# Will this change to a Trainium2 kernel pass its check?

The kernel runs 3 model parts in a row (gptneo, difft, gpt2xl) on the 8 cores of one Trainium2 chip. It is written with Tile and Bass and kept as a source tree under src/, which a build step joins into one file. The check builds it, runs it in the instruction-level simulator with the race detector on, and compares the outputs with a reference. The source before the change passes.

## The change

~~~diff
--- a/src/difft/config.py
+++ b/src/difft/config.py
@@ -9,13 +9,13 @@
     return OWN * len(CHUNKS[c])
 def first_slot(c):
     return OWN if c == "a" else 0
-_AT = {"a": dict(rd0="d.fa", h01="g.db", o1="d.fa", dn1="d.qb", mid1="d.fa", h0="g.ub", qkv="g.ub", att="g.db", o="g.db", mid="g.db", up="d.fa", dn="d.fa", fin="d.qb", out="d.ub", out1="end"),
+_AT = {"a": dict(rd0="d.fa", h01="g.db", o1="d.fa", dn1="d.qb", mid1="d.fa", h0="g.ub", qkv="g.ub", att="g.db", o="g.db", mid="g.db", up="d.fa", dn="d.fa", fin="d.qb", out="x.a", out1="end"),
        "b": dict(rd0="d.ub", h01="d.qb", o1="x.a", dn1="x.f", mid1="d.ub", h0="d.fa", qkv="d.qb", att="d.qb", o="d.ab", mid="x.a", up="d.ub", dn="d.db", fin="x.f", out="end", out1="end")}
 def _per_chunk(name, size, first, last):
     return {f"d.{name}.{c}": (size(c), _AT[c].get(first, first), _AT[c].get(last, last)) for c in CHUNKS}
 BUFFERS = {
-    "d.wqkv": (KD * 576 * 2, "g.ub", "d.qb"),
-    "d.wo": (2 * D * 2, "g.ub", "d.ab"),
+    "d.wqkv": (KD * 576 * 2, "g.fa", "d.qb"),
+    "d.wo": (2 * D * 2, "g.fa", "d.ab"),
     "d.wgu": (KD * 2 * HID * 2, "g.ub", "d.ub"),
     "d.wdn": (KF * D * 2, "g.ub", "d.db"),
     "d.cols": (24 * 4, "g.qa", "x.a"),
--- a/src/gpt2xl/config.py
+++ b/src/gpt2xl/config.py
@@ -14,9 +14,9 @@
     "x.cols": (91 * 4, "g.qa", "end"),
     "x.cols.rows": (256, "load", "g.qa"),
     "x.mask": (4, "load", "x.a"),
-    "x.raw": (B * 512, "g.db", "d.fa"),
-    "x.kT": (2 * B * PITCH * 2, "d.fa", "x.a"),
-    "x.v": (B * 256 * 2, "d.qb", "x.a"),
+    "x.raw": (B * 512, "g.db", "d.qb"),
+    "x.kT": (2 * B * PITCH * 2, "d.qb", "x.a"),
+    "x.v": (B * 256 * 2, "d.ab", "x.a"),
     "x.qz": (6 * ZPITCH * 2, "d.qb", "x.a"),
     "x.x3": (SLOTS * 2, "d.qb", "x.a"),
     "x.hs": (SLOTS * 2, "d.qb", "x.a"),
@@ -37,6 +37,7 @@
     "x.rd": (8 * SLOTS * 2, "d.db", "end"),
     "x.y": (SLOTS * 2, "end", "end"),
     "x.rows": (D * 2, "end", "end"),
+    "x.all": (8 * D * 2, "end", "end"),
 }
 EXCHANGES = {
     "x.h0": ("tokens", "x.hs", "x.h", KD, OWN, 1),
--- a/src/gpt2xl/ffn.py
+++ b/src/gpt2xl/ffn.py
@@ -1,7 +1,9 @@
+from src.common.evac import evac
 from src.common.matmul import weights_still
 from src.common.norm import blocks
+from src.common.transpose import turn
 from src.common.types import ACTF, BF16
-from src.gpt2xl.config import B, D, HID, KD, KF, OWN
+from src.gpt2xl.config import B, D, HID, KD, KF, OWN, OWNERS
 from src.gpt2xl.oproj import partial
 from src.gpt2xl.qkv import sequences
 def up(ctx):
@@ -17,7 +19,15 @@
     w, hid, rows = ctx.xw["dn"], ctx.arena["x.hid"], dict(blocks(HID))
     yield from partial(ctx, "x.d", range(KF), lambda k, d, n: w(k)[:, d * 128 : d * 128 + n], lambda k: hid[0 : rows[k], k, :])
 def finish(ctx):
-    y = ctx.arena.new("x.y", [128, KD, OWN], BF16)
+    a, nc, n = ctx.arena, ctx.nc, OWN
+    y, rows, every = a.new("x.y", [128, KD, n], BF16), a.new("x.rows", [n, D], BF16), a.new("x.all", [n, 8, D], BF16)
+    exchange = ctx.mesh.open("x.all", [every])
     yield from ctx.ex["x.d"].sums(y)
-    ctx.nc.vector.tensor_add(out=y[:], in0=y[:], in1=ctx.arena["x.x1"][:])
+    nc.vector.tensor_add(out=y[:], in0=y[:], in1=a["x.x1"][:])
+    for d0, d1 in ((0, 8), (8, 12)):
+        evac(ctx, rows[:, d0 * 128 : d1 * 128].rearrange("p (b r) -> p b r", r=128), turn(ctx, [y[:, d, :] for d in range(d0, d1)], 128, n))
+    evac(ctx, rows[:, 1536:D], turn(ctx, [y[0:64, 12, :]], 64, n)[:, 0, :])
+    exchange.gather(0, rows[:])
+    exchange.wait(nc.sync, 0)
+    nc.sync.dma_start(out=ctx.outs[2].rearrange("(r j) d -> j r d", j=n), in_=every[:, 0:OWNERS, :])
 
--- a/src/gpt2xl/load.py
+++ b/src/gpt2xl/load.py
@@ -43,9 +43,8 @@
         for pair in range(2):
             bank = turn(ctx, [raw[:, j, 2 * pair : 2 * pair + 2, :].rearrange("p h e -> p (h e)") for j in range(STAGE)], 128, 128)
             evac(ctx, kT[:, pair, n * STAGE : (n + 1) * STAGE, 0:PAST], bank, on="act")
-            yield True
+        yield True
 def values(ctx):
-    ctx.nc.vector.memset(ctx.arena.new("x.qz", [128, 2, 3, ZPITCH], BF16)[:], 0.0)
     ctx.xv = []
     for b in range(0, B, STAGE):
         ctx.xv.append(ctx.arena.piece("x.v", b * 512, [128, STAGE, 4, 64], BF16))
--- a/src/gpt2xl/qkv.py
+++ b/src/gpt2xl/qkv.py
@@ -1,7 +1,7 @@
 from src.common.matmul import weights_still
 from src.common.norm import blocks, mean_f32, mean_of, norm, spread
 from src.common.types import ALU, BF16, F32
-from src.gpt2xl.config import B, D, EPS, GROUP, KD, OWN, OWNERS, PAST, QKV, SCALE
+from src.gpt2xl.config import B, D, EPS, GROUP, KD, OWN, OWNERS, PAST, QKV, SCALE, ZPITCH
 def first_norm(ctx):
     a, nc, n = ctx.arena, ctx.nc, OWN
     x3, h = a.new("x.x3", [128, KD, n], BF16), ctx.ex["x.h0"]
@@ -21,7 +21,8 @@
 def qkv(ctx):
     a, nc = ctx.arena, ctx.nc
     qT, vT = a.new("x.qT", [128, 2, B], F32), a.new("x.vT", [128, 2, B], F32)
-    kT, qz = a["x.kT"], a["x.qz"]
+    kT, qz = a["x.kT"], a.new("x.qz", [128, 2, 3, ZPITCH], BF16)
+    nc.vector.memset(qz[:], 0.0)
     def done(m, bank):
         what, pair = m
         bias = ctx.x(f"b_{what}", pair)
--- a/src/gptneo/config.py
+++ b/src/gptneo/config.py
@@ -7,8 +7,8 @@
     return 128 * len(CHUNKS[c])
 def slots(c):
     return OWN * len(CHUNKS[c])
-_AT = {"a": dict(sum="g.fa", o1="g.ob", dn1="g.ub", qkv="g.qa", att="g.qb", o="g.qb", mid="g.qb", up="g.fa", dn="g.fa", fin="g.ub", out="d.ub", out1="end"),
-       "b": dict(sum="g.db", o1="g.fa", dn1="d.fa", qkv="g.qb", att="g.ob", o="g.ob", mid="g.fa", up="g.ub", dn="g.db", fin="d.fa", out="d.ub", out1="end")}
+_AT = {"a": dict(sum="g.fa", o1="g.ob", dn1="g.ub", qkv="g.qa", att="g.qb", o="g.qb", mid="g.qb", up="g.fa", dn="g.fa", fin="g.ub", out="x.a", out1="end"),
+       "b": dict(sum="g.db", o1="g.fa", dn1="d.fa", qkv="g.qb", att="g.ob", o="g.ob", mid="g.fa", up="g.ub", dn="g.db", fin="d.fa", out="x.a", out1="end")}
 def _per_chunk(name, size, first, last):
     return {f"g.{name}.{c}": (size(c), _AT[c].get(first, first), _AT[c].get(last, last)) for c in CHUNKS}
 BUFFERS = {
--- a/src/schedule.py
+++ b/src/schedule.py
@@ -27,56 +27,53 @@
 def g_qa(c):
     weave(g_qkv.qkv(c, "a"), (prepare(c), 4, 1))
 def g_qb(c):
-    weave(g_qkv.qkv(c, "b"), (chain(g_attn.attention(c, "a"), g_oproj.project(c, "a")), 1, 0.8), (g_oproj.middle(c, "a"), 12, 1))
+    weave(g_qkv.qkv(c, "b"), (chain(g_attn.attention(c, "a"), g_oproj.project(c, "a")), 1, 0.8))
 def g_ob(c):
     run(g_load.weights_down(c))
-    run(g_attn.attention(c, "b"), g_oproj.project(c, "b"))
+    weave(g_attn.attention(c, "b"), (g_oproj.middle(c, "a"), 1, 1.3))
+    run(g_oproj.project(c, "b"))
 def g_fa(c):
-    weave(chain(g_ffn.up(c, "a"), g_ffn.down(c, "a")), (g_oproj.middle(c, "b"), 8, 2.5), (g_finish.sums(c, "a"), 27, 4))
+    d_load.weights1(c)
+    weave(chain(g_ffn.up(c, "a"), g_ffn.down(c, "a")), (g_oproj.middle(c, "b"), 9, 2.5), (g_finish.sums(c, "a"), 27, 4))
 def g_ub(c):
-    c.stream.gate(c.ex["g.d.a"].exchange.got[3])
-    d_load.weights1(c)
+    weave(g_ffn.up(c, "b"), (g_finish.finish(c, "a"), 4, 1), (d_qkv.qkv(c, "a"), 11, 1.2))
+    c.stream.gate(c.ex["d.h0.a"].exchange.got[1])
     d_load.weights2(c)
-    weave(g_ffn.up(c, "b"), (g_finish.finish(c, "a"), 5, 1), (d_qkv.qkv(c, "a"), 13, 1.2))
 def g_db(c):
     x_load.raw_keys(c)
     weave(g_ffn.down(c, "b"), (chain(d_attn.attention(c, "a"), d_oproj.project(c, "a")), 1, 0.9), (d_oproj.middle(c, "a"), 13, 1), (g_finish.sums(c, "b"), 12, 3))
 def d_fa(c):
-    weave(chain(d_ffn.up(c, "a"), d_ffn.down(c, "a"), x_load.keys(c)), (g_finish.finish(c, "b"), 1, 3))
+    weave(chain(d_ffn.up(c, "a"), d_ffn.down(c, "a")), (g_finish.finish(c, "b"), 1, 2))
 def d_qb(c):
     c.stream.gate(c.ex["d.h0.b"].exchange.got[1])
     x_load.weights1(c)
+    main = chain(d_qkv.qkv(c, "b"), x_load.keys(c), x_qkv.qkv(c))
+    weave(main, (chain(d_finish.finish(c, "a"), x_qkv.first_norm(c)), 6, 1), (d_attn.attention(c, "b"), 5, 2))
+def d_ab(c):
     x_load.values(c)
-    c.x_att = x_attn.attention(c)
-    main = chain(d_qkv.qkv(c, "b"), x_qkv.qkv(c), part(c.x_att, 6))
-    weave(main, (chain(d_finish.finish(c, "a"), x_qkv.first_norm(c)), 6, 1), (d_attn.attention(c, "b"), 5, 2.2))
-def d_ab(c):
     run(d_oproj.project(c, "b"))
 def x_a(c):
-    weave(chain(c.x_att, x_oproj.project(c)), (d_oproj.middle(c, "b"), 2, 2))
+    c.out = [Output(c, 0, f"g.nat.{k}", g_config.slots(k), g_config.D) for k in "ab"] + [Output(c, 1, "d.nat.a", d_config.slots("a"), d_config.D)]
+    turns = [o.turn(c.arena[y], o.width) for o, y in zip(c.out, ("g.y.a", "g.y.b", "d.y.a"))]
+    weave(chain(x_attn.attention(c), x_oproj.project(c)), (d_oproj.middle(c, "b"), 4, 2), (chain(*turns), 1, 1))
 def d_ub(c):
+    c.out_sent = output.send(c, "first", c.out)
     c.stream.gate(c.ex["d.h1.b"].exchange.got[1])
     x_load.weights2(c)
     x_load.weights3(c)
-    c.out = [Output(c, 0, f"g.nat.{k}", g_config.slots(k), g_config.D) for k in "ab"] + [Output(c, 1, "d.nat.a", d_config.slots("a"), d_config.D)]
-    turns = [o.turn(c.arena[y], o.width) for o, y in zip(c.out, ("g.y.a", "g.y.b", "d.y.a"))]
-    weave(d_ffn.up(c, "b"), (x_oproj.middle(c), 3, 2), (chain(*turns), 2, 0.7))
-    c.out_sent = output.send(c, "first", c.out)
+    weave(d_ffn.up(c, "b"), (x_oproj.middle(c), 3, 2))
 def d_db(c):
-    run(d_ffn.down(c, "b"))
     tiles = [token_tiles(c, 0, g_config.CHUNKS[k], g_config.OWN) for k in "ab"] + [token_tiles(c, 1, d_config.CHUNKS["a"], d_config.OWN)]
     output.store(c, "first", c.out, c.out_sent, tiles)
+    run(d_ffn.down(c, "b"))
 def x_f(c):
     weave(chain(x_ffn.up(c), x_ffn.down(c)), (d_finish.finish(c, "b"), 8, 4))
 def end(c):
-    y1, y2 = Output(c, 1, "d.nat.b", d_config.slots("b"), d_config.D), Output(c, 2, "x.rows", x_config.OWN, x_config.D)
+    y1 = Output(c, 1, "d.nat.b", d_config.slots("b"), d_config.D)
     run(y1.turn(c.arena["d.y.b"], y1.width))
+    sent = output.send(c, "last", [y1])
     run(x_ffn.finish(c))
-    run(y2.turn(c.arena["x.y"], y2.width))
-    sent = output.send(c, "last", [y1, y2])
-    rows = c.outs[2].rearrange("(r j) d -> r j d", j=x_config.OWN)
-    last = [(slice(0, x_config.OWN), x_config.OWNERS, rows)]
-    output.store(c, "last", [y1, y2], sent, [token_tiles(c, 1, d_config.CHUNKS["b"], d_config.OWN), last])
+    output.store(c, "last", [y1], sent, [token_tiles(c, 1, d_config.CHUNKS["b"], d_config.OWN)])
 PHASES = [
     ("load", ("g.h0.a", "g.h0.b"), lambda c: start(c)),
     ("g.qa", (), lambda c: g_qa(c)),
~~~

## Review

The diff moves buffer lifetimes, moves work between and within phases in src/schedule.py and adds a gather on a new buffer x.all. From the schedule hunk: how are the phases, weave, gates and output steps laid out?

~~~text
$ cat -n src/schedule.py | sed -n '1,80p'
1	from src.common import consts, output
2	from src.common.order import chain, part, run, weave
3	from src.common.output import Output, token_tiles
4	from src.common.shared import open_exchange
5	from src.difft import attn as d_attn, config as d_config, ffn as d_ffn, finish as d_finish, load as d_load, oproj as d_oproj, qkv as d_qkv
6	from src.gpt2xl import attn as x_attn, config as x_config, ffn as x_ffn, load as x_load, oproj as x_oproj, qkv as x_qkv
7	from src.gptneo import attn as g_attn, config as g_config, ffn as g_ffn, finish as g_finish, load as g_load, oproj as g_oproj, qkv as g_qkv
8	def start(c):
9	    g_load.rows(c)
10	    consts.make(c)
11	    g_load.columns(c)
12	    g_qkv.layer_norm(c)
13	    run(g_load.weights1(c))
14	    g_load.more_columns(c)
15	    d_load.small(c)
16	    x_load.small(c)
17	    c.stream.gate(c.ex["g.h0.b"].exchange.got[1])
18	    run(g_load.weights2(c), g_load.weights_up(c))
19	def prepare(c):
20	    c.g.turn()
21	    yield True
22	    yield from g_load.residual(c)
23	    yield True
24	    d_load.work(c)
25	    yield True
26	    c.x.turn()
27	def g_qa(c):
28	    weave(g_qkv.qkv(c, "a"), (prepare(c), 4, 1))
29	def g_qb(c):
30	    weave(g_qkv.qkv(c, "b"), (chain(g_attn.attention(c, "a"), g_oproj.project(c, "a")), 1, 0.8), (g_oproj.middle(c, "a"), 12, 1))
31	def g_ob(c):
32	    run(g_load.weights_down(c))
33	    run(g_attn.attention(c, "b"), g_oproj.project(c, "b"))
34	def g_fa(c):
35	    weave(chain(g_ffn.up(c, "a"), g_ffn.down(c, "a")), (g_oproj.middle(c, "b"), 8, 2.5), (g_finish.sums(c, "a"), 27, 4))
36	def g_ub(c):
37	    c.stream.gate(c.ex["g.d.a"].exchange.got[3])
38	    d_load.weights1(c)
39	    d_load.weights2(c)
40	    weave(g_ffn.up(c, "b"), (g_finish.finish(c, "a"), 5, 1), (d_qkv.qkv(c, "a"), 13, 1.2))
41	def g_db(c):
42	    x_load.raw_keys(c)
43	    weave(g_ffn.down(c, "b"), (chain(d_attn.attention(c, "a"), d_oproj.project(c, "a")), 1, 0.9), (d_oproj.middle(c, "a"), 13, 1), (g_finish.sums(c, "b"), 12, 3))
44	def d_fa(c):
45	    weave(chain(d_ffn.up(c, "a"), d_ffn.down(c, "a"), x_load.keys(c)), (g_finish.finish(c, "b"), 1, 3))
46	def d_qb(c):
47	    c.stream.gate(c.ex["d.h0.b"].exchange.got[1])
48	    x_load.weights1(c)
49	    x_load.values(c)
50	    c.x_att = x_attn.attention(c)
51	    main = chain(d_qkv.qkv(c, "b"), x_qkv.qkv(c), part(c.x_att, 6))
52	    weave(main, (chain(d_finish.finish(c, "a"), x_qkv.first_norm(c)), 6, 1), (d_attn.attention(c, "b"), 5, 2.2))
53	def d_ab(c):
54	    run(d_oproj.project(c, "b"))
55	def x_a(c):
56	    weave(chain(c.x_att, x_oproj.project(c)), (d_oproj.middle(c, "b"), 2, 2))
57	def d_ub(c):
58	    c.stream.gate(c.ex["d.h1.b"].exchange.got[1])
59	    x_load.weights2(c)
60	    x_load.weights3(c)
61	    c.out = [Output(c, 0, f"g.nat.{k}", g_config.slots(k), g_config.D) for k in "ab"] + [Output(c, 1, "d.nat.a", d_config.slots("a"), d_config.D)]
62	    turns = [o.turn(c.arena[y], o.width) for o, y in zip(c.out, ("g.y.a", "g.y.b", "d.y.a"))]
63	    weave(d_ffn.up(c, "b"), (x_oproj.middle(c), 3, 2), (chain(*turns), 2, 0.7))
64	    c.out_sent = output.send(c, "first", c.out)
65	def d_db(c):
66	    run(d_ffn.down(c, "b"))
67	    tiles = [token_tiles(c, 0, g_config.CHUNKS[k], g_config.OWN) for k in "ab"] + [token_tiles(c, 1, d_config.CHUNKS["a"], d_config.OWN)]
68	    output.store(c, "first", c.out, c.out_sent, tiles)
69	def x_f(c):
70	    weave(chain(x_ffn.up(c), x_ffn.down(c)), (d_finish.finish(c, "b"), 8, 4))
71	def end(c):
72	    y1, y2 = Output(c, 1, "d.nat.b", d_config.slots("b"), d_config.D), Output(c, 2, "x.rows", x_config.OWN, x_config.D)
73	    run(y1.turn(c.arena["d.y.b"], y1.width))
74	    run(x_ffn.finish(c))
75	    run(y2.turn(c.arena["x.y"], y2.width))
76	    sent = output.send(c, "last", [y1, y2])
77	    rows = c.outs[2].rearrange("(r j) d -> r j d", j=x_config.OWN)
78	    last = [(slice(0, x_config.OWN), x_config.OWNERS, rows)]
79	    output.store(c, "last", [y1, y2], sent, [token_tiles(c, 1, d_config.CHUNKS["b"], d_config.OWN), last])
80	PHASES = [
~~~

Lines 30 to 33 show middle(c, "a") of gptneo woven in g_qb before; the diff moves it to g_ob, while the hunk of src/gptneo/config.py keeps mid="g.qb" for chunk a. Which buffers of that file begin or end at o or mid?

~~~text
$ cat -n src/gptneo/config.py | sed -n '1,75p'
1	T, D, HEADS, E, HID = 640, 2048, 2, 128, 1024
2	KD, KF = D // 128, HID // 128
3	EPS, SCALE = 1e-5, 0.0884
4	CHUNKS = {"a": (0, 1), "b": (2, 3, 4)}
5	OWN = 16
6	def tokens(c):
7	    return 128 * len(CHUNKS[c])
8	def slots(c):
9	    return OWN * len(CHUNKS[c])
10	_AT = {"a": dict(sum="g.fa", o1="g.ob", dn1="g.ub", qkv="g.qa", att="g.qb", o="g.qb", mid="g.qb", up="g.fa", dn="g.fa", fin="g.ub", out="d.ub", out1="end"),
11	       "b": dict(sum="g.db", o1="g.fa", dn1="d.fa", qkv="g.qb", att="g.ob", o="g.ob", mid="g.fa", up="g.ub", dn="g.db", fin="d.fa", out="d.ub", out1="end")}
12	def _per_chunk(name, size, first, last):
13	    return {f"g.{name}.{c}": (size(c), _AT[c].get(first, first), _AT[c].get(last, last)) for c in CHUNKS}
14	BUFFERS = {
15	    "g.wq": (KD * HEADS * E * 2, "load", "g.qb"),
16	    "g.wk": (KD * HEADS * E * 2, "load", "g.qb"),
17	    "g.wv": (KD * HEADS * E * 2, "load", "g.qb"),
18	    "g.wo": (HEADS * D * 2, "load", "g.ob"),
19	    "g.wup": (KD * HID * 2, "load", "g.ub"),
20	    "g.wdn": (KF * D * 2, "g.ob", "g.db"),
21	    "g.cols1": (32 * 4, "load", "load"),
22	    "g.cols1.rows": (256, "load", "load"),
23	    "g.cols.rows": (256, "load", "g.qa"),
24	    "g.cols": (72 * 4, "g.qa", "d.fa"),
25	    "g.kT": (HEADS * T * 2, "g.qa", "g.ob"),
26	    "g.v": (5 * HEADS * E * 2, "g.qa", "g.ob"),
27	    "g.xT": (KD * 80 * 4, "g.qa", "g.fa"),
28	    "g.xmean": (80 * 4, "g.qa", "g.fa"),
29	    "g.own": (D * 2, "load", "g.qa"),
30	    "g.xn": (D * 2, "load", "g.qa"),
31	    **_per_chunk("h0s", lambda c: KD * slots(c) * 2, "load", "g.qb"),
32	    **_per_chunk("h0", lambda c: KD * tokens(c) * 2, "load", "qkv"),
33	    **_per_chunk("qT", lambda c: HEADS * tokens(c) * 2, "qkv", "att"),
34	    **_per_chunk("mixT", lambda c: HEADS * tokens(c) * 2, "att", "o"),
35	    **_per_chunk("so", lambda c: KD * tokens(c) * 2, "o", "o1"),
36	    **_per_chunk("ro", lambda c: KD * tokens(c) * 2, "o", "mid"),
37	    **_per_chunk("yo", lambda c: KD * slots(c) * 2, "mid", "mid"),
38	    **_per_chunk("x1", lambda c: KD * slots(c) * 4, "mid", "fin"),
39	    **_per_chunk("hs", lambda c: KD * slots(c) * 2, "mid", "up"),
40	    **_per_chunk("hag", lambda c: KD * tokens(c) * 2, "mid", "up"),
41	    **_per_chunk("hid", lambda c: KF * tokens(c) * 2, "up", "dn"),
42	    **_per_chunk("sd", lambda c: KD * tokens(c) * 2, "dn", "dn1"),
43	    **_per_chunk("rd", lambda c: KD * tokens(c) * 2, "dn", "fin"),
44	    **_per_chunk("y", lambda c: KD * slots(c) * 2, "sum", "out"),
45	    **_per_chunk("nat", lambda c: D * 2, "out", "out1"),
46	}
47	EXCHANGES = {}
48	for _c in CHUNKS:
49	    EXCHANGES[f"g.h0.{_c}"] = ("tokens", f"g.h0s.{_c}", f"g.h0.{_c}", KD, slots(_c), 2)
50	    EXCHANGES[f"g.o.{_c}"] = ("sums", f"g.so.{_c}", f"g.ro.{_c}", KD, slots(_c), 2)
51	    EXCHANGES[f"g.h1.{_c}"] = ("tokens", f"g.hs.{_c}", f"g.hag.{_c}", KD, slots(_c), 2)
52	    EXCHANGES[f"g.d.{_c}"] = ("sums", f"g.sd.{_c}", f"g.rd.{_c}", KD, slots(_c), 4)
53	_ALL = ("core_a", "core_b", "hbm")
54	SHARDS = {
55	    **{f"gptneo_w_{n}": (None, _ALL) for n in ("q", "k", "v", "up")},
56	    "gptneo_w_o": (_ALL, None),
57	    "gptneo_w_down": (_ALL, None),
58	    "gptneo_b_up": (_ALL,),
59	}
~~~

Line 36 with line 10 ends g.ro.a in g.qb, and line 37 confines g.yo.a to g.qb; lines 38 to 40 merely start x1, hs and hag there. g.wdn starts in g.ob (line 20). From ctx.arena.new in the diff: does src/common/arena.py place, release or check by these phases?

~~~text
$ cat -n src/common/arena.py | sed -n '1,80p'
1	import random
2	from src.common.types import size_of
3	LINE = 64
4	def _place(names, spans):
5	    placed, offsets = [], {}
6	    for name in names:
7	        size, lo, hi = spans[name]
8	        spot = 0
9	        for start, end in sorted((o, o + n) for o, n, a, b in placed if a <= hi and lo <= b):
10	            if spot + size <= start:
11	                break
12	            spot = max(spot, end)
13	        placed.append((spot, size, lo, hi))
14	        offsets[name] = spot
15	    return offsets, max(o + n for o, n, _, _ in placed)
16	def pack(buffers, order, tries=60):
17	    at, spans = {s: n for n, s in enumerate(order)}, {}
18	    for name, (size, first, last) in buffers.items():
19	        spans[name] = (-(-size // LINE) * LINE, at[first], at[last])
20	        assert at[first] <= at[last], name
21	    need = max(sum(n for n, lo, hi in spans.values() if lo <= s <= hi) for s in range(len(order)))
22	    draw, names = random.Random(1), sorted(spans, key=lambda b: (-spans[b][0], b))
23	    best = _place(names, spans)
24	    for _ in range(tries):
25	        if best[1] > need:
26	            noise = {b: spans[b][0] * (spans[b][2] - spans[b][1] + 1) ** draw.uniform(0, 1) * draw.uniform(0.5, 1.5) for b in names}
27	            best = min(best, _place(sorted(names, key=lambda b: -noise[b]), spans), key=lambda r: r[1])
28	    return best
29	class Arena:
30	    def __init__(self, pool, buffers, order):
31	        self.pool, self.buffers, self.tiles = pool, buffers, {}
32	        self.offsets, self.used = pack(buffers, order)
33	    def new(self, name, shape, dtype):
34	        free = size_of(dtype)
35	        for n in shape[1:]:
36	            free *= n
37	        assert free <= self.buffers[name][0], (name, free, self.buffers[name])
38	        assert name not in self.tiles, name
39	        self.tiles[name] = self.pool.tile(list(shape), dtype, name=name.replace(".", "_"), offset=self.offsets[name])
40	        return self.tiles[name]
41	    def piece(self, name, at, shape, dtype):
42	        free = size_of(dtype)
43	        for n in shape[1:]:
44	            free *= n
45	        assert at + free <= self.buffers[name][0], (name, at, free)
46	        key = f"{name}.{at}"
47	        self.tiles[key] = self.pool.tile(list(shape), dtype, name=key.replace(".", "_"), offset=self.offsets[name] + at)
48	        return self.tiles[key]
49	    def __getitem__(self, name):
50	        return self.tiles[name]
~~~

Yes: lines 9 to 15 let two buffers share bytes when their phase spans are disjoint, and line 39 requests a tile at that offset with no phase check. From middle(c, "a") in g_ob: which tiles does middle create and read in src/gptneo/oproj.py?

~~~text
$ cat -n src/gptneo/oproj.py | sed -n '1,45p'
1	from src.common.evac import evac
2	from src.common.matmul import weights_still
3	from src.common.norm import mean_of, norm, spread
4	from src.common.types import BF16, F32
5	from src.gptneo.config import CHUNKS, D, EPS, HEADS, KD, OWN, slots, tokens
6	def project(ctx, c):
7	    a, n, g = ctx.arena, tokens(c), len(CHUNKS[c])
8	    sums, mixT = ctx.ex[f"g.o.{c}"], a[f"g.mixT.{c}"]
9	    def done(d, bank):
10	        evac(ctx, sums.out(d).rearrange("p s (g i) -> p g s i", g=g), bank.rearrange("p (g s i) -> p g s i", g=g, s=8))
11	        sums.filled(d)
12	    yield from weights_still(ctx, [(d, 128) for d in range(KD)], range(HEADS), lambda h, d: ctx.gw["o"](h)[:, d * 128 : (d + 1) * 128], lambda h: mixT[:, h, :], n, done)
13	def middle(ctx, c):
14	    a, nc, n = ctx.arena, ctx.nc, slots(c)
15	    x1, y = a.new(f"g.x1.{c}", [128, KD, n], F32), a.new(f"g.yo.{c}", [128, KD, n], BF16)
16	    yield from ctx.ex[f"g.o.{c}"].sums(y)
17	    own = slice(CHUNKS[c][0] * OWN, CHUNKS[c][0] * OWN + n)
18	    mean = mean_of(ctx, y, D, n, plus=a["g.xmean"][:, own])
19	    nc.vector.tensor_add(out=x1[:], in0=y[:], in1=a["g.xT"][:, :, own])
20	    yield from norm(ctx, ctx.ex[f"g.h1.{c}"], x1, D, n, EPS, ctx.g("g_m"), ctx.g("b_m"), mean)
21	    nc.gpsimd.tensor_add(out=x1[:], in0=x1[:], in1=spread(ctx.g("b_down"), n))
~~~

Arena lines 9 to 15 make offsets depend on spans and order alone. From Arena and PHASES: where are Arena and its pool built, and which lines open exchanges or stream gates?

~~~text
$ grep -rnE 'Arena\(|tile_pool|sbuf_pool|PHASES|open_exchange|def gate|def gather|def wait|def open|def sums|def send|def store|def weave|def shared|class |phase' src
src/gptneo/finish.py:5:def sums(ctx, c):
src/schedule.py:4:from src.common.shared import open_exchange
src/schedule.py:80:PHASES = [
src/schedule.py:97:ORDER = [name for name, _, _ in PHASES]
src/schedule.py:100:        for _, exchanges, phase in PHASES:
src/schedule.py:102:                open_exchange(ctx, name)
src/schedule.py:103:            phase(ctx)
src/schedule.py:104:            ctx.mesh.next_phase()
src/common/rank0.py:12:def send(mesh, name, blocks):
src/common/ctx.py:6:class Ctx:
src/common/ctx.py:12:    def open(self, stack, buffers, order, plans):
src/common/ctx.py:14:        self.small = stack.enter_context(tc.sbuf_pool(name="small", bufs=4))
src/common/ctx.py:15:        self.work = stack.enter_context(tc.sbuf_pool(name="work", bufs=2))
src/common/ctx.py:16:        self.sums = stack.enter_context(tc.sbuf_pool(name="sums", bufs=1))
src/common/ctx.py:17:        self.arena = Arena(stack.enter_context(tc.sbuf_pool(name="arena", bufs=1)), buffers, order)
src/common/output.py:5:class Output:
src/common/output.py:20:    def store(self, pieces):
src/common/output.py:23:def send(ctx, name, outputs):
src/common/output.py:25:def store(ctx, name, outputs, arrival, pieces):
src/common/arena.py:29:class Arena:
src/common/stream.py:3:class Stream:
src/common/stream.py:7:    def gate(self, arrival):
src/common/stream.py:18:class Panels:
src/common/shared.py:7:class Gathered:
src/common/shared.py:17:    def send(self, p):
src/common/shared.py:25:class Summed:
src/common/shared.py:37:    def sums(self, y):
src/common/shared.py:48:def open_exchange(ctx, name):
src/common/order.py:5:def weave(main, *sides):
src/common/vectors.py:2:class Columns:
src/common/exchange.py:5:class Exchange:
src/common/exchange.py:28:        mesh.flying.append((mesh.phase, f"{self.name}_{piece}", slot, mesh.counts[slot], send))
src/common/exchange.py:31:    def gather(self, piece, send):
src/common/exchange.py:33:    def wait(self, engine, piece):
src/common/exchange.py:37:class Mesh:
src/common/exchange.py:39:        self.ctx, self.first, self.count, self.phase, self.flying, self.owed = ctx, True, 0, 0, [], []
src/common/exchange.py:63:        while self.flying and (len(self.flying) > keep or self.flying[0][0] < self.phase):
src/common/exchange.py:66:    def next_phase(self):
src/common/exchange.py:68:        self.phase += 1
src/common/exchange.py:74:    def open(self, name, tiles):
(46 lines in all)
~~~

Line 15 of src/gptneo/oproj.py creates g.x1 and g.yo, line 16 reads the sums, and the grep put Exchange, Mesh and next_phase in src/common/exchange.py, and the arena pool in ctx.py. How do got, wait, flying and next_phase bind the semaphores to phases and tiles?

~~~text
$ cat -n src/common/exchange.py | sed -n '1,80p'
1	from contextlib import contextmanager
2	from src.common.types import GROUPS
3	RING = 8
4	IN_FLIGHT = 2
5	class Exchange:
6	    def __init__(self, mesh, name, tiles):
7	        self.mesh, self.name, self.tiles, self.waited, self.arrived, self.got = mesh, name, tiles, False, {}, {}
8	        ctx = mesh.ctx
9	        self.ready = ctx.tc.alloc_semaphore(f"ready_{name}", fresh=True)
10	        with mesh.section(f"open_{name}", [t[:] for t in tiles]):
11	            signal = ctx.nc.gpsimd.remote_sem_update_broadcast(self.ready, mesh.signalled, release=[t[:] for t in tiles], bir_kernel_barrier=GROUPS if mesh.first else None)
12	        self.all_ready = signal.ins.remote_sem_inc()
13	        mesh.signals += signal.ins.local_sem_inc()
14	        mesh.first = False
15	    def _send(self, piece, send, **pattern):
16	        mesh, tile = self.mesh, self.tiles[piece]
17	        mesh.retire()
18	        arrived = mesh.ctx.tc.alloc_semaphore(f"got_{self.name}_{piece}", fresh=True)
19	        slot = mesh.slot()
20	        local = mesh.sent[slot]
21	        with mesh.section(f"send_{self.name}_{piece}", [tile[:], send]):
22	            if not self.waited:
23	                mesh.ctx.nc.gpsimd.wait_ge(self.ready, self.all_ready)
24	            go = mesh.ctx.nc.gpsimd.remote_dma_broadcast_einops(tile[:], send, arrived, local, **pattern)
25	        self.waited, self.arrived[piece] = True, (arrived, go.ins.remote_sem_inc())
26	        self.got[piece] = self.arrived[piece]
27	        mesh.counts[slot] += go.ins.local_sem_inc()
28	        mesh.flying.append((mesh.phase, f"{self.name}_{piece}", slot, mesh.counts[slot], send))
29	    def scatter(self, piece, send):
30	        self._send(piece, send, rearrange="R p S f -> S p R f")
31	    def gather(self, piece, send):
32	        self._send(piece, send, repeat="R p f -> S p R f")
33	    def wait(self, engine, piece):
34	        if piece in self.arrived:
35	            (sem, count), tile = self.arrived.pop(piece), self.tiles[piece][:]
36	            self.mesh.await_(engine, f"{self.name}_{piece}", sem, count, tile)
37	class Mesh:
38	    def __init__(self, ctx):
39	        self.ctx, self.first, self.count, self.phase, self.flying, self.owed = ctx, True, 0, 0, [], []
40	        self.signals, self.signalled = 0, ctx.tc.alloc_semaphore("signalled")
41	        self.ring = [ctx.tc.alloc_semaphore(f"step_{i}") for i in range(RING)]
42	        self.sent, self.counts, self.sends = [ctx.tc.alloc_semaphore(f"sent_{i}") for i in range(RING)], [0] * RING, 0
43	    def _step(self):
44	        self.count += 1
45	        return self.ring[self.count % RING]
46	    def slot(self):
47	        self.sends += 1
48	        while any(f[2] == self.sends % RING for f in self.flying):
49	            self.retire(len(self.flying) - 1)
50	        return self.sends % RING
51	    @contextmanager
52	    def section(self, name, tensors):
53	        step = self._step()
54	        with self.ctx.tc.tile_critical(name=name, done={(step, 1): tensors}):
55	            yield
56	            self.ctx.nc.gpsimd.nop().then_inc(step, 1)
57	    def await_(self, engine, name, sem, count, tensor):
58	        step = self._step()
59	        with self.ctx.tc.tile_critical(name=f"wait_{name}", done={(step, 1): [tensor]}):
60	            engine.clobber_nop([engine.lower_ap(tensor)])
61	            engine.wait_ge(sem, count).then_inc(step, 1)
62	    def retire(self, keep=IN_FLIGHT):
63	        while self.flying and (len(self.flying) > keep or self.flying[0][0] < self.phase):
64	            _, name, slot, count, send = self.flying.pop(0)
65	            self.await_(self.ctx.nc.gpsimd, f"sent_{name}", self.sent[slot], count, send)
66	    def next_phase(self):
67	        self.retire(len(self.flying))
68	        self.phase += 1
69	    def close(self):
70	        self.retire(0)
71	        with self.section("close", []):
72	            for sem, count in (*self.owed, (self.signalled, self.signals)):
73	                self.ctx.nc.gpsimd.wait_ge(sem, count)
74	    def open(self, name, tiles):
75	        return Exchange(self, name.replace(".", "_"), tiles)
~~~

Lines 10 to 56 of src/common/exchange.py tie sections to tiles through tile_critical and local counters; next_phase (lines 66 to 68) retires the sends in flight that were made in a phase before the one it ends, and then raises the phase number. g.wdn is placed before middle(a) in g_ob, so Tile's treatment of overlapping tiles decides. From pool.tile with offset in arena.py: where does the library define offset, overlap and release rules?

~~~text
$ grep -rnE 'offset.*(overlap|release|tile)|overlap|deadlock|released' lib/concourse
(library or docs, not printed)
~~~

The library grep showed the code in lib/concourse/tile_scheduler.py lines 119 to 224 that raises and reports a deadlock, but no rule for tiles placed at an offset. Does docs/ state when a tile placed over an earlier one waits, and what becomes of a later read of the earlier one?

~~~text
$ grep -rnE 'offset=|slot wait|tile release|releas(es|ed) (when|after|at|by)|last (use|reader|access)|reuse|recycl' docs
(library or docs, not printed)
~~~

The docs grep pointed to docs/trainium-docs/programming-models/02-tile.md lines 29 to 61: tiles with offsets may overlap, and a first write waits on tiles written earlier there. What does that section say of reading or writing an older tile after a newer one took its bytes?

~~~text
$ cat -n docs/trainium-docs/programming-models/02-tile.md | sed -n '44,68p'
(library or docs, not printed)
~~~

Lines 48 to 63 answer: a tile's first write waits for the last use of tiles written earlier on its bytes, so g.yo.a on bytes of g.wdn would wait for g_db. The packing needs sizes; which buffers of src/gpt2xl/config.py live in g.qb or overlap g.wdn?

~~~text
$ cat -n src/gpt2xl/config.py | sed -n '1,56p'
1	B, D, E, PAST, HID, QKV = 48, 1600, 64, 128, 800, 256
2	KD, KF = -(-D // 128), -(-HID // 128)
3	EPS, SCALE = 1e-5, 0.125
4	KEYS, PITCH = PAST + 1, PAST + 2
5	GROUP, ZPITCH = 16, 16 * 34
6	STAGE = 8
7	OWN, OWNERS = 8, 6
8	SLOTS = KD * OWN
9	BUFFERS = {
10	    "x.wqkv": (KD * 3 * QKV * 2, "d.qb", "x.a"),
11	    "x.wo": (2 * D * 2, "d.qb", "x.a"),
12	    "x.wup": (KD * HID * 2, "d.ub", "x.f"),
13	    "x.wdn": (KF * D * 2, "d.ub", "x.f"),
14	    "x.cols": (91 * 4, "g.qa", "end"),
15	    "x.cols.rows": (256, "load", "g.qa"),
16	    "x.mask": (4, "load", "x.a"),
17	    "x.raw": (B * 512, "g.db", "d.fa"),
18	    "x.kT": (2 * B * PITCH * 2, "d.fa", "x.a"),
19	    "x.v": (B * 256 * 2, "d.qb", "x.a"),
20	    "x.qz": (6 * ZPITCH * 2, "d.qb", "x.a"),
21	    "x.x3": (SLOTS * 2, "d.qb", "x.a"),
22	    "x.hs": (SLOTS * 2, "d.qb", "x.a"),
23	    "x.h": (8 * SLOTS * 2, "d.qb", "x.a"),
24	    "x.x3b": (SLOTS * 4, "d.qb", "d.ub"),
25	    "x.mean": (OWN * 4, "d.qb", "d.ub"),
26	    "x.qT": (2 * B * 4, "d.qb", "x.a"),
27	    "x.vT": (2 * B * 4, "d.qb", "x.a"),
28	    "x.mixT": (2 * B * 2, "x.a", "x.a"),
29	    "x.so": (8 * SLOTS * 2, "x.a", "d.ub"),
30	    "x.ro": (8 * SLOTS * 2, "x.a", "d.ub"),
31	    "x.yo": (SLOTS * 2, "d.ub", "d.ub"),
32	    "x.x1": (SLOTS * 4, "d.ub", "end"),
33	    "x.hs2": (SLOTS * 2, "d.ub", "x.f"),
34	    "x.h2": (8 * SLOTS * 2, "d.ub", "x.f"),
35	    "x.hid": (KF * B * 2, "x.f", "x.f"),
36	    "x.sd": (8 * SLOTS * 2, "d.db", "end"),
37	    "x.rd": (8 * SLOTS * 2, "d.db", "end"),
38	    "x.y": (SLOTS * 2, "end", "end"),
39	    "x.rows": (D * 2, "end", "end"),
40	}
41	EXCHANGES = {
42	    "x.h0": ("tokens", "x.hs", "x.h", KD, OWN, 1),
43	    "x.o": ("sums", "x.so", "x.ro", KD, OWN, 1),
44	    "x.h1": ("tokens", "x.hs2", "x.h2", KD, OWN, 1),
45	    "x.d": ("sums", "x.sd", "x.rd", KD, OWN, 1),
46	}
47	_ALL = ("core_a", "core_b", "hbm")
48	SHARDS = {"gpt2xl_w_up": (None, _ALL), "gpt2xl_b_up": (_ALL,), "gpt2xl_w_down": (_ALL, None)}
~~~

Lines 14 to 16 of src/gpt2xl/config.py put x.cols, x.cols.rows and x.mask in early phases, and x.raw starts in g.db, which g.wdn also reaches; the overlap itself was not shown. Which src/difft/config.py buffers outsize g.wdn, or live in g.qb or g.ob beside it?

~~~text
$ cat -n src/difft/config.py | sed -n '1,52p'
1	T, D, HID, E, VE = 512, 1536, 512, 96, 192
2	KD, KF = D // 128, HID // 128
3	EPS, SCALE, OUT_SCALE, LAM0 = 1e-5, 0.102062073, 0.4, 0.6
4	CHUNKS = {"a": (0,), "b": (1, 2, 3)}
5	OWN = 16
6	def tokens(c):
7	    return 128 * len(CHUNKS[c])
8	def slots(c):
9	    return OWN * len(CHUNKS[c])
10	def first_slot(c):
11	    return OWN if c == "a" else 0
12	_AT = {"a": dict(rd0="d.fa", h01="g.db", o1="d.fa", dn1="d.qb", mid1="d.fa", h0="g.ub", qkv="g.ub", att="g.db", o="g.db", mid="g.db", up="d.fa", dn="d.fa", fin="d.qb", out="d.ub", out1="end"),
13	       "b": dict(rd0="d.ub", h01="d.qb", o1="x.a", dn1="x.f", mid1="d.ub", h0="d.fa", qkv="d.qb", att="d.qb", o="d.ab", mid="x.a", up="d.ub", dn="d.db", fin="x.f", out="end", out1="end")}
14	def _per_chunk(name, size, first, last):
15	    return {f"d.{name}.{c}": (size(c), _AT[c].get(first, first), _AT[c].get(last, last)) for c in CHUNKS}
16	BUFFERS = {
17	    "d.wqkv": (KD * 576 * 2, "g.ub", "d.qb"),
18	    "d.wo": (2 * D * 2, "g.ub", "d.ab"),
19	    "d.wgu": (KD * 2 * HID * 2, "g.ub", "d.ub"),
20	    "d.wdn": (KF * D * 2, "g.ub", "d.db"),
21	    "d.cols": (24 * 4, "g.qa", "x.a"),
22	    "d.cols.rows": (256, "load", "g.qa"),
23	    "d.raw": (768 + 384, "load", "g.qa"),
24	    "d.trig": (4 * 2 * 48 * 2, "load", "d.qb"),
25	    "d.gh": (VE * 4, "g.qa", "d.ab"),
26	    "d.cut": (4, "g.qa", "d.ab"),
27	    "d.kT": (2 * T * 2, "g.ub", "d.ab"),
28	    "d.v": (4 * VE * 2, "g.ub", "d.ab"),
29	    **_per_chunk("h0s", lambda c: KD * slots(c) * 2, "h0", "h01"),
30	    **_per_chunk("h0", lambda c: KD * tokens(c) * 2, "h0", "qkv"),
31	    **_per_chunk("h0n", lambda c: KD * tokens(c) * 2, "qkv", "qkv"),
32	    **_per_chunk("qT", lambda c: 2 * tokens(c) * 2, "qkv", "att"),
33	    **_per_chunk("mixT", lambda c: 2 * tokens(c) * 2, "att", "o"),
34	    **_per_chunk("so", lambda c: KD * tokens(c) * 2, "o", "o1"),
35	    **_per_chunk("ro", lambda c: KD * tokens(c) * 2, "o", "mid"),
36	    **_per_chunk("yo", lambda c: KD * slots(c) * 2, "mid", "mid"),
37	    **_per_chunk("x1", lambda c: KD * slots(c) * 4, "mid", "fin"),
38	    **_per_chunk("hs", lambda c: KD * slots(c) * 2, "mid", "mid1"),
39	    **_per_chunk("hag", lambda c: KD * tokens(c) * 2, "mid", "up"),
40	    **_per_chunk("hid", lambda c: KF * tokens(c) * 2, "up", "dn"),
41	    **_per_chunk("sd", lambda c: KD * tokens(c) * 2, "rd0", "dn1"),
42	    **_per_chunk("rd", lambda c: KD * tokens(c) * 2, "rd0", "fin"),
43	    **_per_chunk("y", lambda c: KD * slots(c) * 2, "fin", "end"),
44	    **_per_chunk("nat", lambda c: D * 2, "out", "out1"),
45	}
46	EXCHANGES = {}
47	for _c in CHUNKS:
48	    EXCHANGES[f"d.h0.{_c}"] = ("tokens", f"d.h0s.{_c}", f"d.h0.{_c}", KD, slots(_c), 2)
49	    EXCHANGES[f"d.o.{_c}"] = ("sums", f"d.so.{_c}", f"d.ro.{_c}", KD, slots(_c), 2)
50	    EXCHANGES[f"d.h1.{_c}"] = ("tokens", f"d.hs.{_c}", f"d.hag.{_c}", KD, slots(_c), 2)
51	    EXCHANGES[f"d.d.{_c}"] = ("sums", f"d.sd.{_c}", f"d.rd.{_c}", KD, slots(_c), 2)
52	_ALL = ("core_a", "core_b", "hbm")
~~~

No difft line lists a buffer larger than g.wdn; d.wgu has 12*1024*2 = 24576 bytes and starts after g.ob. With the spans read, g.yo.a can fall into bytes of g.wdn in a first packing. Who creates and writes g.wdn, and where is it read?

~~~text
$ grep -rnE 'wdn|weights_down|gw\[|def (load|panel|piece|fill)|arena\.piece|pool\.tile|g\.yo|mid_sums|\(sums\)|self\.tiles\[|dma_start|sums\.filled' src
src/gptneo/config.py:20:    "g.wdn": (KF * D * 2, "g.ob", "g.db"),
src/gptneo/ffn.py:11:    yield from weights_still(ctx, [(f, 128) for f in range(KF)], range(KD), lambda k, f: ctx.gw["up"](k)[:, f * 128 : (f + 1) * 128], ctx.ex[f"g.h1.{c}"], n, done, lead=3, pieces=2)
src/gptneo/ffn.py:17:        sums.filled(d)
src/gptneo/ffn.py:18:    yield from weights_still(ctx, [(d, 128) for d in range(KD)], range(KF), lambda k, d: ctx.gw["dn"](k)[:, d * 128 : (d + 1) * 128], lambda k: hid[:, k, :], n, done)
src/gptneo/load.py:12:    w = ctx.gw[name] = Panels(ctx, f"g.w{name}", rows, cols, per, BF16)
src/gptneo/load.py:22:def weights_down(ctx):
src/gptneo/qkv.py:45:    yield from weights_still(ctx, outs, range(KD), lambda k, m: ctx.gw[m[0]](k)[:, m[1] * E : (m[1] + 1) * E], ctx.ex[f"g.h0.{c}"], n, done, lead=2, pieces=2)
src/gptneo/oproj.py:11:        sums.filled(d)
src/gptneo/oproj.py:12:    yield from weights_still(ctx, [(d, 128) for d in range(KD)], range(HEADS), lambda h, d: ctx.gw["o"](h)[:, d * 128 : (d + 1) * 128], lambda h: mixT[:, h, :], n, done)
src/gptneo/oproj.py:15:    x1, y = a.new(f"g.x1.{c}", [128, KD, n], F32), a.new(f"g.yo.{c}", [128, KD, n], BF16)
src/schedule.py:32:    run(g_load.weights_down(c))
src/common/output.py:22:            self.ctx.nc.sync.dma_start(out=out, in_=self.recv[0:cores, own, :])
src/common/arena.py:39:        self.tiles[name] = self.pool.tile(list(shape), dtype, name=name.replace(".", "_"), offset=self.offsets[name])
src/common/arena.py:40:        return self.tiles[name]
src/common/arena.py:41:    def piece(self, name, at, shape, dtype):
src/common/arena.py:47:        self.tiles[key] = self.pool.tile(list(shape), dtype, name=key.replace(".", "_"), offset=self.offsets[name] + at)
src/common/arena.py:48:        return self.tiles[key]
src/common/arena.py:50:        return self.tiles[name]
src/common/stream.py:9:    def load(self, tile, pieces, queues=None):
src/common/stream.py:17:                (queues[n % len(queues)] if queues else self.ctx.nc.sync).dma_start(out=out, in_=in_).then_inc(sem, 16)
src/common/stream.py:25:            self.tiles.append(ctx.arena.piece(name, at, [part, n, cols], dtype))
src/common/stream.py:28:        return self.tiles[k // self.per][0 : min(self.part, self.rows - k * self.part), k % self.per, :]
src/common/stream.py:29:    def load(self, stream, sources):
src/common/stream.py:32:    def loads(self, stream, sources):
src/common/shared.py:6:    return [ctx.arena.piece(name, p * size, [128, *shape], BF16) for p in range(pieces)]
src/common/shared.py:33:    def filled(self, d):
src/common/vectors.py:14:                queue.dma_start(out=stage[row : row + full, :], in_=v[0 : full * 128].rearrange("(r c) -> r c", c=128))
src/common/vectors.py:16:                queue.dma_start(out=stage[row + full : row + full + 1, 0:rest], in_=v[full * 128 : full * 128 + rest].rearrange("(r c) -> r c", r=1))
src/common/exchange.py:16:        mesh, tile = self.mesh, self.tiles[piece]
src/common/exchange.py:35:            (sem, count), tile = self.arrived.pop(piece), self.tiles[piece][:]
src/difft/config.py:20:    "d.wdn": (KF * D * 2, "g.ub", "d.db"),
src/difft/ffn.py:24:        sums.filled(d)
src/difft/load.py:17:    w["dn"] = Panels(ctx, "d.wdn", HID, D, 4, BF16)
src/difft/load.py:24:        nc.scalar.dma_start(out=trig[:, j, :, :], in_=ins[f"difft_{n}"].rearrange("(g p) a -> p g a", p=128))
src/difft/load.py:25:    lam, raw = arena.piece("d.raw", 0, [128, 4, 96], BF16), arena.piece("d.raw", 768, [128, VE], BF16)
src/difft/load.py:26:    nc.scalar.dma_start(out=lam[:].rearrange("p a b -> p (a b)"), in_=ins["difft_lam"].rearrange("a b -> (a b)").partition_broadcast(128))
src/difft/load.py:27:    nc.scalar.dma_start(out=raw[:], in_=ins["difft_g_h"][:].partition_broadcast(128))
src/difft/oproj.py:11:        sums.filled(d)
src/build.py:158:def load(name):
src/gpt2xl/config.py:13:    "x.wdn": (KF * D * 2, "d.ub", "x.f"),
(45 lines in all)
~~~

The grep showed g.w panels built as arena pieces in src/gptneo/load.py line 12 and stream.py line 25, and ctx.gw["dn"] read in src/gptneo/ffn.py line 18; the body of weights_down was not shown. Open: which packing draw is kept, and the gather, gate and output order. Does the build refuse the kernel over a cycle between g.yo.a and g.wdn?

## Verdict

1. The change moves gptneo middle(c, "a") from g_qb to g_ob, after weights_down, but src/gptneo/config.py keeps mid="g.qb" for chunk a. Lines 36 and 37 then end g.ro.a and confine g.yo.a to g.qb.
2. Before, both were used inside that span. Now g.yo.a is created (src/gptneo/oproj.py line 15) while g.wdn (g.ob to g.db, line 20) is live; src/common/arena.py line 9 lets disjoint spans share bytes and line 39 checks no phase.
3. In a first packing, g.wdn, 8*2048*2 = 32768 bytes, lies at 0. There g.ro.a, 16*256*2 = 8192 bytes by its 256 tokens, is likely also below 32768, and g.yo.a, 16*32*2 = 1024 bytes, likely falls in a gap of that region. Later draws of line 24 may differ, so the offset stays likely.
4. The Tile page says a first write waits for the last use of tiles written earlier on those bytes. g.ro.a is older than g.wdn, so the weight load merely waits. g.yo.a is newer: its write would wait for the reads of ctx.gw["dn"] (src/gptneo/ffn.py line 18), and these need chunk a's up, fed by g.h1.a, which middle fills. That is a cycle.
5. Open: the gather on x.all, the moved stream gates, the output order and PHASES were not fully read; they weigh less.
6. Likely outcome: the scheduler reports a deadlock.

Forecast: deadlock.

## The check

~~~text
tile_stack_gptneo_difft_gpt2xl.py: 39 modules, 1399 lines
E   concourse.bass_interp.DeadlockException: Deadlock detected!
E   Tile g_wdn_8192_845 (needed by I-7899, InstRemoteWaitInc from src/common/stream.py:12) is waiting for a slot of tag 'offset=40960 bytes=8192 bufs=1 align_bytes=32' of pool 'arena' (bufs=1); live tiles on the bytes of that tag's free slots: g_ro_a_0_540.
E   If tiles on the same bytes must be live at the same time, give one of them other bytes, for example with offset= or a larger ring window.
Core 0 deadlocked waiting for tile slot g_wdn_8192_845 (space=SB, bytes=1048576, tag=Some("offset=40960 bytes=8192 bufs=1 align_bytes=32_arena_111")) in I-7899
(cores stuck: [0]; every core's waits and its program are in check.log)
1 failed
~~~

## Finding the cause

The build deadlocks, on g_wdn_8192 waiting for live g_ro_a_0, and not on g.yo.a as weighed. From the named line 12 of src/common/stream.py: what does that section hold?

~~~text
$ cat -n src/common/stream.py | sed -n '1,40p'
1	from src.common.types import size_of
2	RING = 16
3	class Stream:
4	    def __init__(self, ctx):
5	        self.ctx, self.sems, self.next = ctx, [ctx.tc.alloc_semaphore(f"stream_{i}") for i in range(RING)], 0
6	        self.behind = None
7	    def gate(self, arrival):
8	        self.behind = arrival
9	    def load(self, tile, pieces, queues=None):
10	        tc, sem = self.ctx.tc, self.sems[self.next % RING]
11	        self.next += 1
12	        with tc.tile_critical(name=f"load_{self.next}", done={(sem, 16 * len(pieces)): [tile[:]]}):
13	            if self.behind:
14	                self.ctx.nc.sync.wait_ge(*self.behind)
15	                self.behind = None
16	            for n, (out, in_) in enumerate(pieces):
17	                (queues[n % len(queues)] if queues else self.ctx.nc.sync).dma_start(out=out, in_=in_).then_inc(sem, 16)
18	class Panels:
19	    def __init__(self, ctx, name, rows, cols, per, dtype, part=128):
20	        self.per, self.rows, self.part, self.cols = per, rows, part, cols
21	        blocks = -(-rows // part)
22	        at, self.tiles = 0, []
23	        for first in range(0, blocks, per):
24	            n = min(per, blocks - first)
25	            self.tiles.append(ctx.arena.piece(name, at, [part, n, cols], dtype))
26	            at += n * cols * size_of(dtype)
27	    def __call__(self, k):
28	        return self.tiles[k // self.per][0 : min(self.part, self.rows - k * self.part), k % self.per, :]
29	    def load(self, stream, sources):
30	        for _ in self.loads(stream, sources):
31	            pass
32	    def loads(self, stream, sources):
33	        p = self.part
34	        for t, tile in enumerate(self.tiles):
35	            r0, pieces = t * self.per * p, []
36	            full = min(self.per, (self.rows - r0) // p)
37	            rest = min(self.rows, r0 + self.per * p) - r0 - full * p
38	            for cols, src in sources:
39	                if full:
40	                    pieces.append((tile[:, 0:full, cols], src[r0 : r0 + full * p, :].rearrange("(k p) e -> p k e", p=p)))
~~~

Line 12 opens a critical section that lists the tile in done=, and line 17 starts the DMAs into it, on sync where no queues are passed. From the piece loop at src/common/shared.py:6 and the name g_ro_a_0: when does Summed create that tile and when is it last read?

~~~text
$ cat -n src/common/shared.py | sed -n '1,60p'
1	from src.common.types import BF16
2	def _tiles(ctx, name, shape, pieces):
3	    size = 2
4	    for s in shape:
5	        size *= s
6	    return [ctx.arena.piece(name, p * size, [128, *shape], BF16) for p in range(pieces)]
7	class Gathered:
8	    def __init__(self, ctx, send, recv, k, n, pieces):
9	        self.ctx, self.pieces, self.per, self.n = ctx, pieces, k // pieces, n
10	        self.mine = _tiles(ctx, send, (self.per, n), pieces)
11	        self.all = _tiles(ctx, recv, (8, self.per * n), pieces)
12	        self.exchange = ctx.mesh.open(recv, self.all)
13	    def own(self, p):
14	        return self.mine[p]
15	    def span(self, p):
16	        return p * self.per, (p + 1) * self.per
17	    def send(self, p):
18	        self.exchange.gather(p, self.mine[p][:].rearrange("p k n -> p (k n)"))
19	    def received(self, p):
20	        self.exchange.wait(self.ctx.nc.vector, p)
21	        return self.all[p][:].rearrange("p r (k n) -> p r k n", n=self.n)
22	    def __call__(self, k):
23	        self.exchange.wait(self.ctx.nc.tensor, k // self.per)
24	        return self.all[k // self.per][:].rearrange("p r (k n) -> p r k n", n=self.n)[:, :, k % self.per, :]
25	class Summed:
26	    def __init__(self, ctx, send, recv, k, n, pieces):
27	        self.ctx, self.pieces, self.per, self.n = ctx, pieces, k // pieces, n
28	        self.parts = _tiles(ctx, send, (8, self.per, n), pieces)
29	        self.all = _tiles(ctx, recv, (8, self.per * n), pieces)
30	        self.exchange = ctx.mesh.open(recv, self.all)
31	    def out(self, d):
32	        return self.parts[d // self.per][:, :, d % self.per, :]
33	    def filled(self, d):
34	        if d % self.per == self.per - 1:
35	            p = d // self.per
36	            self.exchange.scatter(p, self.parts[p][:].rearrange("p s d n -> p s (d n)"))
37	    def sums(self, y):
38	        for p in range(self.pieces):
39	            out = y[:, p * self.per : (p + 1) * self.per, :].rearrange("p k n -> p (k n)")
40	            self.exchange.wait(self.ctx.nc.vector, p)
41	            add, recv = self.ctx.nc.vector.tensor_add, self.all[p]
42	            add(out=recv[:, 0:4, :], in0=recv[:, 0:4, :], in1=recv[:, 4:8, :])
43	            add(out=recv[:, 0:2, :], in0=recv[:, 0:2, :], in1=recv[:, 2:4, :])
44	            add(out=out, in0=recv[:, 0, :], in1=recv[:, 1, :])
45	            if p < self.pieces - 1:
46	                yield True
47	KINDS = {"tokens": Gathered, "sums": Summed}
48	def open_exchange(ctx, name):
49	    kind, *plan = ctx.plans[name]
50	    ctx.ex[name] = KINDS[kind](ctx, *plan)
~~~

Summed creates g.ro.a pieces at opening (line 29), and sums reads them as tensor_adds in middle (lines 41 to 44). A cure that moves mid also moves g.hs.a and g.hag.a, made when g.h1.a is opened. In which phase do the remaining lines of src/schedule.py open g.h1.a and g.o.a?

~~~text
$ cat -n src/schedule.py | sed -n '24,103p'
24	    d_load.work(c)
25	    yield True
26	    c.x.turn()
27	def g_qa(c):
28	    weave(g_qkv.qkv(c, "a"), (prepare(c), 4, 1))
29	def g_qb(c):
30	    weave(g_qkv.qkv(c, "b"), (chain(g_attn.attention(c, "a"), g_oproj.project(c, "a")), 1, 0.8))
31	def g_ob(c):
32	    run(g_load.weights_down(c))
33	    weave(g_attn.attention(c, "b"), (g_oproj.middle(c, "a"), 1, 1.3))
34	    run(g_oproj.project(c, "b"))
35	def g_fa(c):
36	    d_load.weights1(c)
37	    weave(chain(g_ffn.up(c, "a"), g_ffn.down(c, "a")), (g_oproj.middle(c, "b"), 9, 2.5), (g_finish.sums(c, "a"), 27, 4))
38	def g_ub(c):
39	    weave(g_ffn.up(c, "b"), (g_finish.finish(c, "a"), 4, 1), (d_qkv.qkv(c, "a"), 11, 1.2))
40	    c.stream.gate(c.ex["d.h0.a"].exchange.got[1])
41	    d_load.weights2(c)
42	def g_db(c):
43	    x_load.raw_keys(c)
44	    weave(g_ffn.down(c, "b"), (chain(d_attn.attention(c, "a"), d_oproj.project(c, "a")), 1, 0.9), (d_oproj.middle(c, "a"), 13, 1), (g_finish.sums(c, "b"), 12, 3))
45	def d_fa(c):
46	    weave(chain(d_ffn.up(c, "a"), d_ffn.down(c, "a")), (g_finish.finish(c, "b"), 1, 2))
47	def d_qb(c):
48	    c.stream.gate(c.ex["d.h0.b"].exchange.got[1])
49	    x_load.weights1(c)
50	    main = chain(d_qkv.qkv(c, "b"), x_load.keys(c), x_qkv.qkv(c))
51	    weave(main, (chain(d_finish.finish(c, "a"), x_qkv.first_norm(c)), 6, 1), (d_attn.attention(c, "b"), 5, 2))
52	def d_ab(c):
53	    x_load.values(c)
54	    run(d_oproj.project(c, "b"))
55	def x_a(c):
56	    c.out = [Output(c, 0, f"g.nat.{k}", g_config.slots(k), g_config.D) for k in "ab"] + [Output(c, 1, "d.nat.a", d_config.slots("a"), d_config.D)]
57	    turns = [o.turn(c.arena[y], o.width) for o, y in zip(c.out, ("g.y.a", "g.y.b", "d.y.a"))]
58	    weave(chain(x_attn.attention(c), x_oproj.project(c)), (d_oproj.middle(c, "b"), 4, 2), (chain(*turns), 1, 1))
59	def d_ub(c):
60	    c.out_sent = output.send(c, "first", c.out)
61	    c.stream.gate(c.ex["d.h1.b"].exchange.got[1])
62	    x_load.weights2(c)
63	    x_load.weights3(c)
64	    weave(d_ffn.up(c, "b"), (x_oproj.middle(c), 3, 2))
65	def d_db(c):
66	    tiles = [token_tiles(c, 0, g_config.CHUNKS[k], g_config.OWN) for k in "ab"] + [token_tiles(c, 1, d_config.CHUNKS["a"], d_config.OWN)]
67	    output.store(c, "first", c.out, c.out_sent, tiles)
68	    run(d_ffn.down(c, "b"))
69	def x_f(c):
70	    weave(chain(x_ffn.up(c), x_ffn.down(c)), (d_finish.finish(c, "b"), 8, 4))
71	def end(c):
72	    y1 = Output(c, 1, "d.nat.b", d_config.slots("b"), d_config.D)
73	    run(y1.turn(c.arena["d.y.b"], y1.width))
74	    sent = output.send(c, "last", [y1])
75	    run(x_ffn.finish(c))
76	    output.store(c, "last", [y1], sent, [token_tiles(c, 1, d_config.CHUNKS["b"], d_config.OWN)])
77	PHASES = [
78	    ("load", ("g.h0.a", "g.h0.b"), lambda c: start(c)),
79	    ("g.qa", (), lambda c: g_qa(c)),
80	    ("g.qb", ("g.o.a", "g.h1.a"), lambda c: g_qb(c)),
81	    ("g.ob", ("g.o.b",), lambda c: g_ob(c)),
82	    ("g.fa", ("g.h1.b", "g.d.a"), lambda c: g_fa(c)),
83	    ("g.ub", ("d.h0.a",), lambda c: g_ub(c)),
84	    ("g.db", ("g.d.b", "d.o.a", "d.h1.a"), lambda c: g_db(c)),
85	    ("d.fa", ("d.h0.b", "d.d.a"), lambda c: d_fa(c)),
86	    ("d.qb", ("x.h0",), lambda c: d_qb(c)),
87	    ("d.ab", ("d.o.b",), lambda c: d_ab(c)),
88	    ("x.a", ("d.h1.b", "x.o"), lambda c: x_a(c)),
89	    ("d.ub", ("x.h1", "d.d.b"), lambda c: d_ub(c)),
90	    ("d.db", ("x.d",), lambda c: d_db(c)),
91	    ("x.f", (), lambda c: x_f(c)),
92	    ("end", (), lambda c: end(c)),
93	]
94	ORDER = [name for name, _, _ in PHASES]
95	def trace(ctx):
96	    with ctx.tc.manual_schedule():
97	        for _, exchanges, phase in PHASES:
98	            for name in exchanges:
99	                open_exchange(ctx, name)
100	            phase(ctx)
101	            ctx.mesh.next_phase()
102	        ctx.mesh.close()
~~~

Line 80 of src/schedule.py opens g.o.a and g.h1.a in g.qb; in g_ob, weights_down on line 32 is traced before middle(c, "a") on line 33. Is the deadlock cured when mid of chunk a becomes g.ob and g.h1.a is opened there too, beside g.o.b?

The message names g_wdn_8192, needed by the load section of src/common/stream.py line 12, waiting for bytes of the live tile g_ro_a_0. The change moved middle(c, "a") from g_qb to g_ob, where src/schedule.py line 33 traces it after weights_down on line 32. Its sums (src/common/shared.py lines 40 to 44) are the last reads of g.ro.a. But mid="g.qb" in line 10 of src/gptneo/config.py still ends g.ro.a in g.qb, so arena.py line 9 let g.wdn share its bytes. The load waits for g.ro.a, whose last reads are traced after it, and the build stops there. g.yo.a has the same stale span. With mid at g.ob, g.hs.a and g.hag.a also start there, so the fix also opens g.h1.a in g.ob instead of on line 80.

~~~diff
--- a/src/gptneo/config.py
+++ b/src/gptneo/config.py
@@ -7,7 +7,7 @@
     return 128 * len(CHUNKS[c])
 def slots(c):
     return OWN * len(CHUNKS[c])
-_AT = {"a": dict(sum="g.fa", o1="g.ob", dn1="g.ub", qkv="g.qa", att="g.qb", o="g.qb", mid="g.qb", up="g.fa", dn="g.fa", fin="g.ub", out="x.a", out1="end"),
+_AT = {"a": dict(sum="g.fa", o1="g.ob", dn1="g.ub", qkv="g.qa", att="g.qb", o="g.qb", mid="g.ob", up="g.fa", dn="g.fa", fin="g.ub", out="x.a", out1="end"),
        "b": dict(sum="g.db", o1="g.fa", dn1="d.fa", qkv="g.qb", att="g.ob", o="g.ob", mid="g.fa", up="g.ub", dn="g.db", fin="d.fa", out="x.a", out1="end")}
 def _per_chunk(name, size, first, last):
     return {f"g.{name}.{c}": (size(c), _AT[c].get(first, first), _AT[c].get(last, last)) for c in CHUNKS}
--- a/src/schedule.py
+++ b/src/schedule.py
@@ -77,8 +77,8 @@
 PHASES = [
     ("load", ("g.h0.a", "g.h0.b"), lambda c: start(c)),
     ("g.qa", (), lambda c: g_qa(c)),
-    ("g.qb", ("g.o.a", "g.h1.a"), lambda c: g_qb(c)),
-    ("g.ob", ("g.o.b",), lambda c: g_ob(c)),
+    ("g.qb", ("g.o.a",), lambda c: g_qb(c)),
+    ("g.ob", ("g.h1.a", "g.o.b"), lambda c: g_ob(c)),
     ("g.fa", ("g.h1.b", "g.d.a"), lambda c: g_fa(c)),
     ("g.ub", ("d.h0.a",), lambda c: g_ub(c)),
     ("g.db", ("g.d.b", "d.o.a", "d.h1.a"), lambda c: g_db(c)),
~~~

The build likely gets past g_wdn_8192, because g.ro.a and g.yo.a now hold bytes of their own through g.ob and g.hs.a and g.hag.a start where g.h1.a is opened. The run then likely passes; the gather on x.all and the moved output steps remain unproven.

~~~text
tile_stack_gptneo_difft_gpt2xl.py: 39 modules, 1399 lines
Relative error of output 0 in the simulator: 4.757e-03
Relative error of output 1 in the simulator: 6.747e-03
Relative error of output 2 in the simulator: 8.115e-03
1 passed
~~~

The fix was run again with one part left out at a time (lines of the changed kernel):
- src/gptneo/config.py:10: needed; without it: E   concourse.bass_interp.DeadlockException: Deadlock detected!
- src/schedule.py:80: not needed, the check passes without it.

What is left of the fix, which passes:

~~~diff
--- a/src/gptneo/config.py
+++ b/src/gptneo/config.py
@@ -7,7 +7,7 @@
     return 128 * len(CHUNKS[c])
 def slots(c):
     return OWN * len(CHUNKS[c])
-_AT = {"a": dict(sum="g.fa", o1="g.ob", dn1="g.ub", qkv="g.qa", att="g.qb", o="g.qb", mid="g.qb", up="g.fa", dn="g.fa", fin="g.ub", out="x.a", out1="end"),
+_AT = {"a": dict(sum="g.fa", o1="g.ob", dn1="g.ub", qkv="g.qa", att="g.qb", o="g.qb", mid="g.ob", up="g.fa", dn="g.fa", fin="g.ub", out="x.a", out1="end"),
        "b": dict(sum="g.db", o1="g.fa", dn1="d.fa", qkv="g.qb", att="g.ob", o="g.ob", mid="g.fa", up="g.ub", dn="g.db", fin="d.fa", out="x.a", out1="end")}
 def _per_chunk(name, size, first, last):
     return {f"g.{name}.{c}": (size(c), _AT[c].get(first, first), _AT[c].get(last, last)) for c in CHUNKS}
~~~

## Why

The change moves `middle(c, "a")` from `g_qb` to `g_ob`, behind `weights_down`, while line 10 of `src/gptneo/config.py` still ends `g.ro.a` in g.qb. `g.wdn` starts in g.ob, so the packer could give it the same bytes, and the build stopped with `g_wdn_8192` waiting for live `g_ro_a_0`. Setting chunk a's `mid` to g.ob alone passed; this also shifts spans of `g.yo.a`, `g.x1.a`, `g.hs.a` and `g.hag.a`, so the runs do not isolate `g.ro.a`.

The verdict named deadlock, but step 4 took the load's wait for `g.ro.a` as harmless; the last reads of `g.ro.a`, the sums in `middle`, are traced after that load.

In these runs, tracing the last reads of `g.ro.a` after the load of `g.wdn`, outside the span of `g.ro.a`, failed; reads inside that span held.

Read before the verdict: src/schedule.py:1-80, src/gptneo/config.py:1-75, src/common/arena.py:1-80, src/gptneo/oproj.py:1-45, src/common/exchange.py:1-80, docs/trainium-docs/programming-models/02-tile.md:44-68, src/gpt2xl/config.py:1-56, src/difft/config.py:1-52.
